# Will this change to a Trainium2 kernel pass its check?

The kernel runs 4 model parts in a row (falcon, t5enc, olmo, t5dec) on the 8 cores of one Trainium2 chip. It is written with Tile and Bass and kept as a source tree under src/, which a build step joins into one file. The check builds it, runs it in the instruction-level simulator with the race detector on, and compares the outputs with a reference. The source before the change passes.

## The change

~~~diff
--- a/src/common/constants.py
+++ b/src/common/constants.py
@@ -30,6 +30,7 @@
         self.nc.gpsimd.memset(self.masks[:], 0.0)
         mark(self, self.causal, base=0, pattern=[[-1, P]], step=1, value=MASKED, compare=ALU.is_ge)
     def make_late(self):
+        self.make_masks()
         self.nc.gpsimd.tensor_copy(self.identf[:], self.ident[:])
         self.nc.gpsimd.memset(self.ones[:], 1.0)
         self.nc.gpsimd.memset(self.ones8[:], 1.0)
--- a/src/falcon/attention.py
+++ b/src/falcon/attention.py
@@ -1,38 +1,40 @@
 from src.common.arena import view
-from src.common.hw import ALU, AX, BF, F32, MASKED, P, tokens
+from src.common.hw import ALU, BF, F32, MASKED, P, half_rows, tokens
 from src.common.planner import Later, act_us, mm_us
 from src.common.products import evacuate, transpose_blocks
 from src.common.routes import NEAR_ENGINES, other_die, same_die
 from src.common.softmax import exponents, mix_values, over_own_sums, reduce_sum
-from src.falcon.config import DH, HC, NB
+from src.falcon.config import DH, HC, NB, STRIP
 def plan_max(k, op, j, m8):
     nc = k.nc
     q, keys = tokens(j), (j + 1) * P
+    rest = max(0, keys - 512)
     m8a = k.tile("m8a", [P, HC], F32, bufs=2)
     maxed = []
     for pair in range(2):
-        for lo in range(0, keys, 512):
-            n = min(512, keys - lo)
+        for lo, n in ((0, rest), (rest, keys - rest)) if rest else ((0, keys),):
             s = [Later(lambda e=e: k.bank(f"s{e}")) for e in range(2)]
             def pe(pair=pair, lo=lo, n=n, s=s):
                 for e in range(2):
-                    out, rhs = s[e].open()[:, :n], k.ka[:, pair, e, lo : lo + n]
-                    nc.tensor.matmul(out, lhsT=k.qa[:, pair, e, q], rhs=rhs, start=True, stop=True)
-            deps = [k.q_done[j]] + [k.k_done[b] for b in range(lo // P, (lo + n) // P)] + k.ready_alibi
-            sc = op(f"s{pair}.{lo}", {"pe": (mm_us(n, 2), pe)}, deps, 0.5, opens=("s0", "s1"))
+                    rows, out = half_rows(e), s[e].open()[:, :n]
+                    rhs = k.ka[rows, pair, e, lo : lo + n]
+                    nc.tensor.matmul(out, lhsT=k.qa[rows, pair, e, q], rhs=rhs, start=True, stop=True)
+            deps = [k.q_done[j]] + [k.k_done[b] for b in range(lo // P, (lo + n) // P)] + k.ready_strips
+            sc = op(f"s{pair}.{lo}", {"pe": (mm_us(n), pe)}, deps, 0.5, opens=("s0", "s1"))
             last = lo + n == keys
             for e in range(2):
                 h = 2 * pair + e
-                def dve(h=h, e=e, lo=lo, n=n, s=s, last=last):
-                    if not last:
-                        nc.vector.tensor_reduce(m8a[:, h : h + 1], s[e][:, :n], axis=AX.X, op=ALU.max)
-                        return
-                    start, mask = m8a[:, h : h + 1] if lo else MASKED, k.consts.masks[:, 512 - n :]
+                def dve(h=h, e=e, n=n, s=s, last=last):
+                    strip, one = k.strips[h], slice(h, h + 1)
+                    alibi, result = (strip[:, STRIP - n :], m8) if last else (strip[:, :n], m8a)
+                    start = m8a[:, one] if last and rest else MASKED
                     k.junk.write(
                         lambda junk: reduce_sum(
-                            k, junk[:, :n], s[e][:, :n], mask, m8[:, h : h + 1], scale=1.0, start=start, op=ALU.max
+                            k, junk[:, :n], s[e][:, :n], alibi, result[:, one], scale=1.0, start=start, op=ALU.max
                         )
                     )
+                    if not last and j > 4:
+                        nc.vector.tensor_tensor(m8a[:, one], m8a[:, one], k.offsets[:, j, one], ALU.subtract)
                 d = op(f"max{h}.{lo}", {"dve": (0.1 + n / 960.0, dve)}, [sc], 0.1, closes=[(sc, f"s{e}")])
                 if last:
                     maxed.append(d)
@@ -46,18 +48,20 @@
         st = Later(lambda: k.bank("st", (P, 2, 4, P)))
         def pe(b0=b0, nb=nb, st=st):
             t = st.open()
-            for e in range(2):
-                for i in range(nb):
-                    b = b0 + i
-                    pairs = [(k.ka[:, pair, e, tokens(b)], k.qa[:, pair, e, q])]
-                    if b == j:
-                        pairs.append((k.consts.ident[:], k.mask_t[:]))
-                    k.products(t[:, e, i, :], pairs)
+            for i in range(nb):
+                for e in range(2):
+                    pairs = [(k.ka[:, pair, e, tokens(b0 + i)], k.qa[:, pair, e, q])]
+                    k.products(t[:, e, i, :], pairs, last=b0 + i < j, skip_group_check=b0 + i == j)
+            for n in range(2) if b0 + nb > j else ():
+                for e in range(2):
+                    rows, at = half_rows(e), 64 * (1 + e - n)
+                    mask = [(k.mask_k[rows, at : at + P], k.mask_q[rows, rows])]
+                    k.products(t[:, e, j - b0, half_rows(n)], mask, first=False, last=n == 1, skip_group_check=True)
         def act(b0=b0, nb=nb, st=st):
             t = pts.opened()
             exponents(k, t[:, :, b0 : b0 + nb, :], st[:, :, :nb, :], scale=0.125)
-        cost = mm_us(P, 2 * nb + (2 if b0 + nb > j else 0))
-        sc = op(f"st{pair}.{b0}", {"pe": (cost, pe)}, [start], 0.2, opens="st")
+        cost = mm_us(P, 2 * nb + (1 if b0 + nb > j else 0))
+        sc = op(f"st{pair}.{b0}", {"pe": (cost, pe)}, [start, *k.ready_alibi], 0.2, opens="st")
         exps.append(op(f"exp{pair}.{b0}", {"act": (act_us(2 * nb * P), act)}, [sc], 0.2, closes=[sc]))
         k.last_exp = exps[-1]
     return pts, exps
@@ -70,7 +74,8 @@
     small = Later(lambda: k.bank("pv", (P, 512), F32, name="small"))
     def cols():
         dst = mc[:].rearrange("p a (b c) -> p a b c", b=2)[:, :, ::-1, 0]
-        nc.vector.tensor_scalar(dst, m8[:].rearrange("p (a b) -> p a b", a=2), -1.0, None, ALU.mult)
+        maxima, offset = (t.rearrange("p (a b) -> p a b", a=2) for t in (m8[:], k.offsets[:, j, :]))
+        nc.vector.scalar_tensor_tensor(dst, maxima, -1.0, offset, op0=ALU.mult, op1=ALU.subtract)
     turned = lambda: view(small.tile, 0, [2, P])
     mixed = lambda: view(small.tile, 4 * P, [HC, DH + 1], F32)
     def turn_max():
--- a/src/falcon/config.py
+++ b/src/falcon/config.py
@@ -9,6 +9,7 @@
 FFC = FF // 4
 KF = FFC // P
 EPS = 1e-5
+STRIP = 512 + P
 HANDED = 3
 def input_shard_spec():
     return {
--- a/src/falcon/constants.py
+++ b/src/falcon/constants.py
@@ -1,9 +1,10 @@
 import numpy as np
 from src.common.hw import ACTF, ALU, BF, F32, KD, MASKED, P
+from src.common.constants import mark
 from src.common.planner import Later, mm_us
 from src.common.routes import share
 from src.common.stream import Load
-from src.falcon.config import HC, T
+from src.falcon.config import HC, NB, STRIP, T
 def plan_constants(k):
     nc, op = k.nc, k.op
     k.plan_warm = lambda name, count, after, prio: op(
@@ -68,7 +69,8 @@
     k.zero_rest = lambda after: k.zeroed.extend(piece(n, [after]) for n in range(4, 8))
 def plan_alibi(k, after):
     nc, op = k.nc, k.op
-    k.mask_t = k.tile("mask_t", [P, P], BF)
+    k.mask_k = k.tile("mask_k", [P, 2 * P], BF)
+    k.mask_q = k.tile("mask_q", [P, P], BF)
     slope = k.tile("slope", [P, HC], BF)
     k.m_cols = [k.tile(f"m_cols{n}", [P, 2, P], BF) for n in range(2)]
     rows = np.zeros((3, T), np.float32)
@@ -80,11 +82,11 @@
         for pair in range(2):
             k.stream.plain("gpsimd", k.ka[64:67, pair, 0, :], const[:, :])
             k.stream.plain("gpsimd", k.ka[0:3, pair, 1, :], const[:, :])
-    def mask_t():
-        nc.gpsimd.memset(k.mask_t[:], 0.0)
-        nc.gpsimd.affine_select(
-            k.mask_t[:], k.mask_t[:], pattern=[[1, P]], compare_op=ALU.is_ge, fill=MASKED, base=0, channel_multiplier=-1
-        )
+    def masks():
+        nc.gpsimd.memset(k.mask_k[:], 1.0)
+        mark(k, k.mask_k[:], base=-65, pattern=[[1, 2 * P]], step=-1, value=0.0, compare=ALU.is_ge)
+        nc.gpsimd.memset(k.mask_q[:], 0.0)
+        mark(k, k.mask_q[:], base=-1, pattern=[[1, P]], step=-1, value=MASKED, compare=ALU.is_ge)
     def columns():
         for mc in k.m_cols:
             nc.vector.memset(mc[:], 0.0)
@@ -104,11 +106,29 @@
     load = lambda: k.stream.plain("gpsimd", slope[:], k.ins["slope"][:].unsqueeze(0).broadcast_to((P, HC)))
     sl = op("slope", {"pool": (1.0, load)}, [k.ready_ident], prio=0.6, lag=3.0)
     kr = op("key_rows", {"pool": (2.4, key_rows)}, [*k.zeroed, after], prio=2, lag=3.0)
-    masks = (("mask_t", mask_t), ("masks", k.consts.make_masks))
-    ma = [op(name, {"pool": (1.6, make)}, [after], prio=2) for name, make in masks]
+    k.ready_strips = plan_strips(k, slope, [sl, after])
+    ma = op("masks", {"pool": (1.6, masks)}, [after], prio=4)
     co = op("m_cols", {"dve": (0.85, columns)}, [sl, after], prio=3)
     tu = op("turn_aux_c", {"pe": (0.2, turn)}, [co, k.ready_ident], prio=3, opens="acc")
     cc = op("aux_c", {"dve": (0.1, lambda: nc.vector.tensor_copy(col[:], consts[:]))}, [tu], prio=3, closes=[tu])
     fi = [op(f"fill_qa{p}{e}", {"dve": (0.5, fill(p, e))}, [cc, *k.zeroed], prio=3) for p in range(2) for e in range(2)]
-    k.ready_alibi = [kr, *ma, *fi]
+    k.ready_alibi = [kr, ma, *fi]
+def plan_strips(k, slope, deps):
+    pool = k.nc.gpsimd
+    k.strips = [k.at(f"strip{h}", [P, STRIP], F32, f"strip{h}") for h in range(HC)]
+    slope8, k.offsets = k.tile("slope8", [P, HC], F32), k.tile("offsets", [P, NB, HC], F32)
+    def steps():
+        pool.iota(k.strips[-1][:], pattern=[[1, STRIP]], base=0, channel_multiplier=0, allow_small_or_imprecise_dtypes=True)
+        pool.tensor_scalar(slope8[:], slope[:], 8.0, None, ALU.mult)
+    def offsets():
+        for j in range(NB):
+            pool.tensor_scalar(k.offsets[:, j, :], slope8[:], float(P * (j - 4)), None, ALU.mult)
+    def strip(h):
+        def run():
+            pool.tensor_scalar(k.strips[h][:], k.strips[-1][:], slope8[:, h : h + 1], None, ALU.mult)
+            mark(k, k.strips[h][:, STRIP - P :], base=0, pattern=[[-1, P]], step=1, value=MASKED, compare=ALU.is_ge)
+        return run
+    first = k.op("steps", {"pool": (0.9, steps)}, deps, prio=2)
+    rest = [k.op(f"strip{h}", {"pool": (1.2, strip(h))}, [first], prio=2 + h / 10) for h in range(HC)]
+    return [*rest, k.op("offsets", {"pool": (0.8, offsets)}, [first], prio=3)]
 
--- a/src/falcon/plan.py
+++ b/src/falcon/plan.py
@@ -10,9 +10,10 @@
     x2=80,
     mix_src=88,
     x=92, xn=100, h=108, w_qkv=124, v=148, ka=153, qa=161, pt=169, mix=181, junk=182,
+    mask_q=152.25, mask_k=152.5, strip0=184, strip1=186.5, strip2=200.75, strip3=203.25,
     w_up2=92, w_up3=108, w_down1=124, w_down2=140, recv=156, part=168, rest=181,
 )
-SHELVES = ((189, 201),)
+SHELVES = ((189, 200.75),)
 RINGS = dict(acc=(0, 1), s0=(2,), s1=(7,), st=(3,), pv=(5, 6))
 PLAN = Plan(PLACES, SHELVES, RINGS)
 SLOTS_UP = 2 * 2 + 3 * NS + 2
~~~

## Review

Nothing has been printed so far beyond the change itself, which moves the ALiBi bias of the row maximum into strips and adds six new entries to PLACES. What are TOP, LINE and the shelf packing rule in src/common/arena.py, and does a strip at 184, 186.5, 200.75 or 203.25 with 640 float columns stay within those limits?

~~~text
$ cat -n src/common/arena.py | sed -n '1,80p'
1	from src.common.hw import BF, F32, P, size_of, width
2	KB = 1024
3	SBUF_BYTES = 212_832
4	CONST_BYTES = 2_112
5	TOP = SBUF_BYTES - CONST_BYTES
6	BANKS, BANK_BYTES = 8, 2048
7	LINE = 32
8	def at_kb(kb):
9	    at = int(kb * KB)
10	    assert at == kb * KB and at % LINE == 0, kb
11	    return at
12	def lines(size):
13	    return -(-size // LINE) * LINE
14	class Arena:
15	    def __init__(self, sbuf, psum):
16	        self.sbuf, self.psum, self.rooms = sbuf, psum, []
17	    def tile(self, name, shape, dtype, at, limit=TOP):
18	        size = width(shape, dtype)
19	        assert 0 <= at and at + size <= limit, f"{name}: {at} + {size} is beyond {limit}"
20	        return self.sbuf.tile(list(shape), dtype, name=name, offset=at)
21	    def bank(self, index, shape=(P, 512), dtype=F32, name="bank"):
22	        assert 0 <= index and index * BANK_BYTES + width(shape, dtype) <= BANKS * BANK_BYTES, (name, index)
23	        return self.psum.tile(list(shape), dtype, name=name, offset=index * BANK_BYTES)
24	    def close(self):
25	        for room in self.rooms:
26	            stale = room.places.keys() - room.taken
27	            assert not stale, f"places that nobody took: {sorted(stale)}"
28	class Ring:
29	    def __init__(self, members):
30	        self.members, self.turn = list(members), -1
31	    def next(self):
32	        self.turn = (self.turn + 1) % len(self.members)
33	        return self.members[self.turn]
34	class Plan:
35	    def __init__(self, places, shelves=(), rings=None):
36	        self.places, self.shelves, self.rings = places, shelves, rings or {}
37	        for lo, hi in shelves:
38	            assert at_kb(lo) < at_kb(hi) <= TOP, (lo, hi)
39	class Room:
40	    def __init__(self, arena, plan):
41	        self.arena, self.plan, self.places = arena, plan, plan.places
42	        self.shelves = [[at_kb(lo), at_kb(hi)] for lo, hi in plan.shelves]
43	        self.rings = {name: Ring(banks) for name, banks in plan.rings.items()}
44	        self.shelved, self.turns, self.taken = {}, {}, set()
45	        arena.rooms.append(self)
46	    def _shelve(self, name, size):
47	        for shelf in self.shelves:
48	            if shelf[0] + size <= shelf[1]:
49	                shelf[0] += size
50	                return shelf[0] - size
51	        raise AssertionError(f"no shelf has {size} bytes for {name}: {self.shelves}")
52	    def tile(self, name, shape, dtype=BF, *, place=None, plus=0, bufs=1):
53	        size, key = lines(width(shape, dtype)), place or name
54	        self.taken.add(key)
55	        if key in self.places:
56	            at = at_kb(self.places[key]) + plus
57	            for lo, hi in self.plan.shelves:
58	                assert at + bufs * size <= at_kb(lo) or at >= at_kb(hi), f"{name} reaches into the shelf {lo}..{hi}"
59	        else:
60	            if key not in self.shelved:
61	                self.shelved[key] = self._shelve(key, bufs * size)
62	            at = self.shelved[key]
63	        if bufs > 1:
64	            at += self.turns.setdefault(key, Ring(range(bufs))).next() * size
65	        return self.arena.tile(name, shape, dtype, at)
66	    def bank(self, key, shape=(P, 512), dtype=F32, name=None):
67	        index = self.rings[key].next() if key in self.rings else key
68	        return self.arena.bank(index, shape, dtype, name or f"bank{index}")
69	def view(tile, offset, shape, dtype=BF):
70	    unit, size = size_of(tile.dtype), width([P, *shape], dtype)
71	    assert offset % unit == 0 and size % unit == 0, (offset, size)
72	    part = tile[:, offset // unit : (offset + size) // unit]
73	    if dtype != tile.dtype:
74	        part = part.bitcast(dtype)
75	    if len(shape) == 1:
76	        return part
77	    names = "abcd"[: len(shape)]
78	    return part.rearrange(f"p ({' '.join(names)}) -> p {' '.join(names)}", **dict(zip(names[1:], shape[1:])))
79	def flat(ap, keep=1):
80	    names = "abcdef"[: len(ap.shape)]
~~~

src/common/arena.py puts TOP at 210720 bytes; a strip is 640 times 4, or 2560 bytes, so the strip at 203.25 KB ends at 210688 and fits. The shelf shrinks by 256 bytes. Which tiles of src/falcon go to the shelf, and which are placed with k.at, and with what sizes?

~~~text
$ grep -rnE '\.tile\(|\.at\(|def at|Rotating|k\.junk|tile = ' src/falcon
src/falcon/output.py:8:    tiles = (k.at(place, [P, 8, DC], BF, f"y{s}", plus=plus) for s, (place, plus) in zip(range(NS), places))
src/falcon/output.py:10:    k.own = [k.at("mix_src", [P, DC], BF, f"own{s}", plus=s * KB) for s in range(HANDED)]
src/falcon/output.py:15:    cut, tile = slice(lo, lo + width), k.gathered[s]
src/falcon/layer.py:21:        slots = lambda place, shape: (self.at(place, shape, BF, f"{place}_{s}", plus=s * 4 * KB) for s in range(NS))
src/falcon/layer.py:22:        self.h_mid = self.lands(self.at("h", [P, 8, KD // 4 * P], BF, "h_mid", plus=8 * KB))
src/falcon/layer.py:23:        self.h_in = self.lands(self.at("h_in", [P, 8, KD // 2 * P], BF, "h_in"))
src/falcon/layer.py:28:    def attention_and_up(self):
src/falcon/layer.py:35:        self.junk = Unread(self.tc, [self.at("junk", [P, 512], BF, f"junk{n}", plus=n * KB) for n in range(2)])
src/falcon/layer.py:36:        mix_src = [self.at("mix_src", [P, 2, 2, P], BF, f"mix_src{s}", plus=s * KB) for s in range(NS)]
src/falcon/layer.py:57:        recv = (self.at("recv", [P, 3, DC], BF, f"recv{s}", plus=s * 3 * KB) for s in range(NS))
src/falcon/mlp.py:23:        hid = k.tile("hid0", [P, KF, P], BF)
src/falcon/mlp.py:25:        hid = k.at("h2", [P, KF, P], BF, f"hid{s}", plus=(s - 1) * 4 * KB)
src/falcon/mlp.py:49:    part = k.at("part", [P, width], BF, f"part{s}_{i}_{lo}", plus=((3 * s + i - 1) * DC + lo) * 2)
src/falcon/mlp.py:52:        done = {steps.at("copied", 1): [part, t], steps.at("products", 1): [k.hid[s], *k.w_down[i]]}
src/falcon/mlp.py:81:    rest = k.at("rest", [P, DC], F32, f"rest{s}", plus=s * 2 * KB)
src/falcon/constants.py:17:    raw = k.tile("ga_ba_raw", [P, 2, KD], BF)
src/falcon/constants.py:18:    ab = k.tile("ga_ba", [P, 2, KD], F32)
src/falcon/constants.py:26:        own = k.tile("ga_ba_" + tag, [P, 2, n], F32)
src/falcon/constants.py:38:    raw = k.tile("rows_" + names[0], [sum(count), P], BF)
src/falcon/constants.py:39:    out = k.tile("cols_" + names[0], [P, sum(count)], F32)
src/falcon/constants.py:57:    k.ka = k.at("ka", [P, 2, 2, T], BF, "ka")
src/falcon/constants.py:58:    k.qa = k.at("qa", [P, 2, 2, T], BF, "qa")
src/falcon/constants.py:71:    k.mask_t = k.tile("mask_t", [P, P], BF)
src/falcon/constants.py:72:    slope = k.tile("slope", [P, HC], BF)
src/falcon/constants.py:73:    k.m_cols = [k.tile(f"m_cols{n}", [P, 2, P], BF) for n in range(2)]
src/falcon/constants.py:99:    col = k.tile("aux_c_sb", [P, 2], F32)
src/falcon/attention.py:11:    m8a = k.tile("m8a", [P, HC], F32, bufs=2)
src/falcon/attention.py:31:                    k.junk.write(
src/falcon/attention.py:42:    pts = Later(lambda: k.at("pt", [P, 2, NB, P], BF, "pt", bufs=3))
src/falcon/attention.py:67:    m8 = k.tile("m8", [P, HC], F32, bufs=2)
src/falcon/attention.py:95:    mix = k.at("mix", [P, HC, DH], BF, "mix", bufs=2)
src/falcon/attention.py:97:        rec = k.tile("rec", [P, HC], F32, bufs=2)
src/falcon/qkv.py:16:            w = k.at("w_qkv", [P, size, FC], BF, f"{name}_sb{part}", plus=(8 * n + 4 * part) * KB)
src/falcon/qkv.py:23:    k.v = k.at("v", [P, NB, HC, DH + 1], BF, "v")
src/falcon/qkv.py:75:    x, ops = k.at("x", [P, D], BF, f"x{b}", plus=b * 4 * KB), []
src/falcon/qkv.py:86:    x = k.at("x_late", [P, D], BF, f"x{tag}", plus=plus)
src/falcon/qkv.py:98:    h0 = k.at("h", [P, 2, KD, P], BF, "h0")
src/falcon/qkv.py:113:        own = k.at("x_late", [P, n, P], BF, "own_" + tag, plus={"q": 8, "h": 10}[tag] * KB)
src/falcon/ln1.py:9:    out = k.tile(name, [P, 1], F32, bufs=3)
src/falcon/ln1.py:10:    ve = k.tile(name + "_ve", [P, 1], F32, bufs=3)
(50 lines in all)
~~~

The list shows mask_t on the shelf, and layer.py line 35 puts junk at 182 plus n KB, n being 0 or 1. Ops now in question: strip3 doubles as source of strips 0 to 2; fills may trail the maxima. How does src/falcon/attention.py order the max, turn_max and score ops against fills and ready_alibi?

~~~text
$ cat -n src/falcon/attention.py | sed -n '36,115p'
36	                d = op(f"max{h}.{lo}", {"dve": (0.1 + n / 960.0, dve)}, [sc], 0.1, closes=[(sc, f"s{e}")])
37	                if last:
38	                    maxed.append(d)
39	    return maxed
40	def plan_weights(k, op, j, pair, start):
41	    q = tokens(j)
42	    pts = Later(lambda: k.at("pt", [P, 2, NB, P], BF, "pt", bufs=3))
43	    exps = []
44	    for b0 in range(0, j + 1, 4):
45	        nb = min(4, j + 1 - b0)
46	        st = Later(lambda: k.bank("st", (P, 2, 4, P)))
47	        def pe(b0=b0, nb=nb, st=st):
48	            t = st.open()
49	            for e in range(2):
50	                for i in range(nb):
51	                    b = b0 + i
52	                    pairs = [(k.ka[:, pair, e, tokens(b)], k.qa[:, pair, e, q])]
53	                    if b == j:
54	                        pairs.append((k.consts.ident[:], k.mask_t[:]))
55	                    k.products(t[:, e, i, :], pairs)
56	        def act(b0=b0, nb=nb, st=st):
57	            t = pts.opened()
58	            exponents(k, t[:, :, b0 : b0 + nb, :], st[:, :, :nb, :], scale=0.125)
59	        cost = mm_us(P, 2 * nb + (2 if b0 + nb > j else 0))
60	        sc = op(f"st{pair}.{b0}", {"pe": (cost, pe)}, [start], 0.2, opens="st")
61	        exps.append(op(f"exp{pair}.{b0}", {"act": (act_us(2 * nb * P), act)}, [sc], 0.2, closes=[sc]))
62	        k.last_exp = exps[-1]
63	    return pts, exps
64	def plan_attention(k, j, mix_src):
65	    nc, q = k.nc, tokens(j)
66	    op = lambda name, ways, deps, prio, **how: k.op(f"att{j}.{name}", ways, deps, 10 + j + prio, f"att{j}", **how)
67	    m8 = k.tile("m8", [P, HC], F32, bufs=2)
68	    maxed = plan_max(k, op, j, m8)
69	    mc = k.m_cols[j % 2]
70	    small = Later(lambda: k.bank("pv", (P, 512), F32, name="small"))
71	    def cols():
72	        dst = mc[:].rearrange("p a (b c) -> p a b c", b=2)[:, :, ::-1, 0]
73	        nc.vector.tensor_scalar(dst, m8[:].rearrange("p (a b) -> p a b", a=2), -1.0, None, ALU.mult)
74	    turned = lambda: view(small.tile, 0, [2, P])
75	    mixed = lambda: view(small.tile, 4 * P, [HC, DH + 1], F32)
76	    def turn_max():
77	        small.open()
78	        transpose_blocks(k, turned(), [mc[:, pair, :] for pair in range(2)])
79	    def put(engine):
80	        for e, r in ((0, slice(64, 67)), (1, slice(0, 3))):
81	            evacuate(k, engine, k.qa[r, :, e, q], turned()[r])
82	    a = op("cols", {"dve": (0.1, cols)}, maxed, 0.3)
83	    b = op("turn_max", {"pe": (mm_us(P, 2), turn_max)}, [a], 0.1, opens="pv")
84	    c = op("aux_q", {"dve": (0.55, lambda: put("dve")), "act": (0.8, lambda: put("act"))}, [b], 0.1)
85	    pv_done = []
86	    for pair in range(2):
87	        pts, exps = plan_weights(k, op, j, pair, c)
88	        def weigh(pair=pair, pts=pts):
89	            for e in range(2):
90	                h = 2 * pair + e
91	                blocks = range(j + 1)
92	                mix_values(k, mixed()[:, h, :], (pts[:, e, b, :] for b in blocks), (k.v[:, b, h, :] for b in blocks))
93	        deps = [*exps, *(k.v_done[b] for b in range(j + 1))]
94	        pv_done.append(op(f"pv{pair}", {"pe": (mm_us(DH + 1, 2 * (j + 1)), weigh)}, deps, 0.0))
95	    mix = k.at("mix", [P, HC, DH], BF, "mix", bufs=2)
96	    def over_sums():
97	        rec = k.tile("rec", [P, HC], F32, bufs=2)
98	        over_own_sums(k, mix[:], mixed(), rec[:])
99	    def turn_mix():
100	        pairs = [mix[:, 2 * f : 2 * f + 2, :].rearrange("p h e -> p (h e)") for f in range(2)]
101	        transpose_blocks(k, turned(), pairs)
102	    def out(engine):
103	        for f in range(2):
104	            evacuate(k, engine, mix_src[:, j % 2, f, :], turned()[:, f, :], bias=k.vec("b_v", f))
105	    d = op("divide", {"dve": (0.75, over_sums)}, pv_done, 0.0)
106	    e = op("turn_mix", {"pe": (mm_us(P, 2), turn_mix)}, [d], 0.0)
107	    return op("mix", {"act": (0.6, lambda: out("act")), "dve": (0.5, lambda: out("dve"))}, [e], 0.0, closes=[b])
108	def plan_exchange_mix(k, s, mix_src, deps):
109	    def plan(rank):
110	        place = lambda to: k.mix_in[s][:, rank ^ to, :, :]
111	        lanes = [(NEAR_ENGINES, rank // 4, same_die(rank))]
112	        lanes += [(engines, 1 - rank // 4, cores) for engines, cores in other_die(rank)]
113	        return [(engines, mix_src[:, block], [(to, place(to)) for to in cores]) for engines, block, cores in lanes]
114	    send = lambda: k.ex.deliver(f"mix{s}", plan, [k.mix_in[s]], settle="late")
115	    return k.send(f"send_mix{s}", send, deps, 8, (8.0, 8.0, 10.0, 16.0)[s])
~~~

With attention.py in view, the other side is the alibi setup whose fills write qa rows. How do fill, columns and the op list at the end of src/falcon/constants.py write qa and m_cols, and with which priorities?

~~~text
$ cat -n src/falcon/constants.py | sed -n '80,116p'
80	        for pair in range(2):
81	            k.stream.plain("gpsimd", k.ka[64:67, pair, 0, :], const[:, :])
82	            k.stream.plain("gpsimd", k.ka[0:3, pair, 1, :], const[:, :])
83	    def mask_t():
84	        nc.gpsimd.memset(k.mask_t[:], 0.0)
85	        nc.gpsimd.affine_select(
86	            k.mask_t[:], k.mask_t[:], pattern=[[1, P]], compare_op=ALU.is_ge, fill=MASKED, base=0, channel_multiplier=-1
87	        )
88	    def columns():
89	        for mc in k.m_cols:
90	            nc.vector.memset(mc[:], 0.0)
91	            for at in (1, 2):
92	                dst = mc[:].rearrange("p a (b c) -> p a b c", b=2)[:, :, ::-1, at]
93	                nc.vector.tensor_scalar(dst, slope[:].rearrange("p (a b) -> p a b", a=2), 8.0, None, ALU.mult)
94	    consts = Later(lambda: k.bank("acc", (P, 2), F32, name="aux_c"))
95	    def turn():
96	        t, one = consts.open(), k.consts.ident[:, 0:1]
97	        for pair in range(2):
98	            nc.tensor.matmul(t[:, pair : pair + 1], lhsT=k.m_cols[0][:, pair, :], rhs=one, start=True, stop=True)
99	    col = k.tile("aux_c_sb", [P, 2], F32)
100	    def fill(pair, e):
101	        r = (slice(64, 67), slice(0, 3))[e]
102	        row = k.qa[r, pair, e, :]
103	        return lambda: nc.vector.tensor_scalar(row, row, col[r, pair : pair + 1], None, ALU.add)
104	    load = lambda: k.stream.plain("gpsimd", slope[:], k.ins["slope"][:].unsqueeze(0).broadcast_to((P, HC)))
105	    sl = op("slope", {"pool": (1.0, load)}, [k.ready_ident], prio=0.6, lag=3.0)
106	    kr = op("key_rows", {"pool": (2.4, key_rows)}, [*k.zeroed, after], prio=2, lag=3.0)
107	    masks = (("mask_t", mask_t), ("masks", k.consts.make_masks))
108	    ma = [op(name, {"pool": (1.6, make)}, [after], prio=2) for name, make in masks]
109	    co = op("m_cols", {"dve": (0.85, columns)}, [sl, after], prio=3)
110	    tu = op("turn_aux_c", {"pe": (0.2, turn)}, [co, k.ready_ident], prio=3, opens="acc")
111	    cc = op("aux_c", {"dve": (0.1, lambda: nc.vector.tensor_copy(col[:], consts[:]))}, [tu], prio=3, closes=[tu])
112	    fi = [op(f"fill_qa{p}{e}", {"dve": (0.5, fill(p, e))}, [cc, *k.zeroed], prio=3) for p in range(2) for e in range(2)]
113	    k.ready_alibi = [kr, *ma, *fi]
~~~

In src/falcon/attention.py lines 82 to 84, cols and aux_q depend on maxed; with the change maxed rests on ready_strips, so m_cols memset and fill_qa (constants.py lines 90 and 103) are ordered before them by emission order alone. How does src/common/planner.py pick ops, by prio or readiness? Does it put strip0, strip1 and strip2 ahead of strip3?

~~~text
$ cat -n src/common/planner.py | sed -n '1,80p'
1	from src.common.arena import lines
2	from src.common.hw import BF, width
3	from src.common.order import hold_back
4	from src.common.program import Layer
5	from src.common.stream import Load
6	SEM_US = 0.12
7	def mm_us(n, count=1):
8	    return count * max(n / 1950.0 + 0.0005, 0.026)
9	def act_us(n, scaled=False):
10	    return (0.27 if scaled else 0.18) + n / 1200.0
11	def dve_us(n, rate=1):
12	    return 0.07 + n / (960.0 * rate)
13	class Op:
14	    __slots__ = ("name", "ways", "deps", "prio", "opens", "closes", "lag", "end", "seq", "engine", "last", "pace")
15	    def __init__(self, name, ways, deps, prio, opens, closes, lag, seq, pace):
16	        self.name, self.ways, self.prio, self.lag = name, ways, prio, lag
17	        self.opens = (opens,) if isinstance(opens, str) else opens or ()
18	        self.closes = [c if isinstance(c, tuple) else (c, c.opens[0]) for c in closes]
19	        self.deps = [d for d in (*deps, pace) if d is not None]
20	        self.seq, self.end, self.engine, self.last, self.pace = seq, None, None, None, pace
21	class Planner:
22	    def __init__(self, tc, banks):
23	        self.tc, self.ops, self.clock = tc, [], {}
24	        self.slots = {tag: [0.0] * n for tag, n in banks.items()}
25	        self.turn = {tag: 0 for tag in banks}
26	    def op(self, name, ways, deps=(), prio=0, opens=None, closes=(), lag=SEM_US, pace=None):
27	        one = Op(name, ways, deps, prio, opens, list(closes), lag, len(self.ops), pace)
28	        self.ops.append(one)
29	        return one
30	    def _start(self, o, eng):
31	        ready = 0.0
32	        for d in o.deps:
33	            ready = max(ready, d.end + (d.lag if d.engine != eng else 0.0))
34	        for tag in o.opens:
35	            slot = self.slots[tag][self.turn[tag]]
36	            if slot is None:
37	                return None
38	            ready = max(ready, slot)
39	        return max(ready, self.clock.get(eng, 0.0))
40	    def _pick(self, avail):
41	        first, able = {}, {}
42	        for o in avail:
43	            found = [(s + cost, s, eng) for eng, (cost, _) in o.ways.items() if (s := self._start(o, eng)) is not None]
44	            if found:
45	                _, start, eng = min(found)
46	                able.setdefault(eng, []).append((start, o))
47	                first[eng] = min(first.get(eng, start), start)
48	        assert able, "planner: every available op waits for a PSUM bank, such as " + avail[0].name
49	        eng = min(first, key=first.get)
50	        start, o = min(
51	            ((start, o) for start, o in able[eng] if start <= first[eng] + 0.02), key=lambda so: (so[1].prio, so[1].seq)
52	        )
53	        return o, eng, start
54	    def run(self):
55	        waits, users, avail, held = {}, {}, [], {}
56	        for o in self.ops:
57	            pending = [d for d in o.deps if d.end is None]
58	            for d in pending:
59	                users.setdefault(d, []).append(o)
60	            if pending:
61	                waits[o] = len(pending)
62	            else:
63	                avail.append(o)
64	        self.ops = []
65	        while avail:
66	            o, eng, start = self._pick(avail)
67	            avail.remove(o)
68	            for tag in o.opens:
69	                turn = self.turn[tag]
70	                held[o, tag], self.slots[tag][turn] = turn, None
71	                self.turn[tag] = (turn + 1) % len(self.slots[tag])
72	            cost, emit = o.ways[eng]
73	            o.engine, o.end = eng, start + cost
74	            self.clock[eng] = o.end
75	            o.last = emit()
76	            if o.pace:
77	                hold_back(self.tc, o.last.ins, o.pace.last, "pacing")
78	            for opener, tag in o.closes:
79	                assert (opener, tag) in held, f"planner: {o.name} closes {opener.name}, which holds no bank"
80	                self.slots[tag][held.pop((opener, tag))] = o.end + SEM_US
~~~

src/common/planner.py lines 40 to 53 pick, per engine, the lowest prio among ops startable within 0.02 of the first, so strip0 to strip3 (2.0, 2.1, 2.2, 2.3) run in order and the source strip is overwritten last: closed. Which prios and banks in src/falcon/qkv.py compete with turn_aux_c and fill_qa?

~~~text
$ cat -n src/falcon/qkv.py | sed -n '12,84p'
12	    k.w_qkv, k.ready_w = {}, {}
13	    for n, (name, prio, parts) in enumerate((("w_k", 0.15, 2), ("w_q", 0.35, 1), ("w_v", 0.4, 1))):
14	        size, loads = KD // parts, []
15	        for part in range(parts):
16	            w = k.at("w_qkv", [P, size, FC], BF, f"{name}_sb{part}", plus=(8 * n + 4 * part) * KB)
17	            src = by_partition(k.ins[name][:, :])[:, part * size : (part + 1) * size, :]
18	            loads.append((w, k.load(f"{name}{part}", 1.0 / parts, lambda w=w, src=src: [Load(w, src)], prio=prio)))
19	        for half in range(2):
20	            w, op = loads[half * parts // 2]
21	            k.w_qkv[name, half] = w if parts == 2 else w[:, 8 * half : 8 * half + 8, :]
22	            k.ready_w[name, half] = op
23	    k.v = k.at("v", [P, NB, HC, DH + 1], BF, "v")
24	    k.op("v_ones", {"dve": (0.1, lambda: k.nc.vector.memset(k.v[:, :, :, DH], 1.0))}, prio=0)
25	def plan_kq(k, n, name, rhs, cols, deps, prio, after=None):
26	    scope = f"qkv{n}"
27	    bias, dst = {"w_k": ("b_k", k.ka), "w_q": ("b_q", k.qa)}[name]
28	    size = cols.stop - cols.start
29	    acc = Later(lambda: k.bank("acc", (P, 2, 256), name="kq"))
30	    step = 4 if size > P else 8
31	    def pe(f, lo):
32	        w = lambda d: k.w_qkv[name, d // 8][:, d % 8, tokens(f)]
33	        pairs = ((w(d), rhs(d)) for d in range(lo, lo + step))
34	        k.products(acc.opened()[:, f, :size], pairs, first=lo == 0, last=lo + step == KD)
35	    needs = lambda lo: [k.ready_w[name, lo // 8], *(deps[d] for d in range(lo, lo + step))]
36	    steps = [
37	        (f"{f}.{lo}", mm_us(size, step), lambda f=f, lo=lo: pe(f, lo), needs(lo))
38	        for f in range(2) for lo in range(0, KD, step)
39	    ]
40	    first, prev = k.sum_op(f"{name[2]}{n}", steps, prio, scope, "acc", after)
41	    k.last_pe = prev
42	    def out_of(engine, fs):
43	        def run():
44	            for f in fs:
45	                for e in range(2):
46	                    r = half_rows(e)
47	                    last = evacuate(k, engine, dst[r, f, e, cols], acc[r, f, :size], bias=k.vec(bias, f)[r])
48	            return last
49	        return run
50	    def out(name, fs, deps, closes=()):
51	        ways = {
52	            "act": (2 * len(fs) * act_us(size, True), out_of("act", fs)),
53	            "dve": (2 * len(fs) * (0.15 + dve_us(size)), out_of("dve", fs)),
54	        }
55	        if n < 2:
56	            del ways["dve"]
57	        return k.op(name, ways, [*deps, k.ready_vec[bias], *k.zeroed], 9, scope, closes=closes)
58	    if n < 2:
59	        half = out(f"{name[2]}{n}.out0", (0,), [prev])
60	        return out(f"{name[2]}{n}.out1", (1,), [prev, half], [first])
61	    return out(f"{name[2]}{n}.out", (0, 1), [prev], [first])
62	def plan_v(k, b, lhs, deps, prio, after=None, bank="acc"):
63	    scope = f"qkv{b // 2}"
64	    acc = Later(lambda: k.bank(bank, (P, FC), name="v_acc"))
65	    def pe(lo):
66	        pairs = ((lhs(d), k.w_qkv["w_v", d // 8][:, d % 8, :]) for d in range(lo, lo + 4))
67	        k.products(acc.opened()[:], pairs, first=lo == 0, last=lo + 4 == KD)
68	    needs = lambda lo: [k.ready_w["w_v", lo // 8], *(deps[d] for d in range(lo, lo + 4))]
69	    steps = [(lo, mm_us(FC, 4), lambda lo=lo: pe(lo), needs(lo)) for lo in range(0, KD, 4)]
70	    first, prev = k.sum_op(f"v{b}", steps, prio, scope, bank, after)
71	    out_of = lambda e: lambda: evacuate(k, e, k.v[:, b, :, 0:DH], acc[:].rearrange("p (h e) -> p h e", h=HC))
72	    ways = {"act": (act_us(FC), out_of("act")), "dve": (0.06 + dve_us(FC), out_of("dve"))}
73	    return k.op(f"v{b}.out", ways, [prev], 9, scope, closes=[first])
74	def plan_load_x(k, b, parts, prio):
75	    x, ops = k.at("x", [P, D], BF, f"x{b}", plus=b * 4 * KB), []
76	    for i in range(parts):
77	        c = slice(i * D // parts, (i + 1) * D // parts)
78	        src = k.ins["x"][tokens(b), c]
79	        if parts > 1:
80	            emit = lambda c=c, src=src: k.stream.plain("sync", x[:, c], src)
81	            ops.append(k.op(f"x{b}.{i}", {"sp": (0.5 / parts / 0.29, emit)}, prio=prio, lag=2.3))
82	        else:
83	            ops.append(k.load(f"x{b}", 0.5, lambda src=src: [Load(x, src)], prio=prio))
84	    return x, [ops[i * parts // 4] for i in range(4)]
~~~

qkv.py gives evacuations prio 9, below turn_aux_c and fill_qa at prio 3, so fills likely precede aux_q at 10.1 + j. Next is the mask arithmetic and the new strips: what are MASKED, half_rows, tokens and size_of in src/common/hw.py?

~~~text
$ grep -rnE 'MASKED|def |return|^P|ALU|DH|NB|^T\b|HC|FF|^D|DC|NS' src/common/hw.py
3:ALU, AX, ENG = mybir.AluOpType, mybir.AxisListType, mybir.EngineType
5:P = 128
6:D = 2048
11:MASKED = -(2.0**100)
13:DIE = ("core_b", "hbm")
14:def tokens(i):
15:    return slice(i * P, (i + 1) * P)
16:def half_rows(e):
17:    return slice(64 * e, 64 * e + 64)
18:def size_of(dtype):
19:    return mybir.dt.size(dtype)
20:def width(shape, dtype):
24:    return n
~~~

hw.py line 11 gives MASKED as minus 2 to the 100, so 64 of them stay finite: mask arithmetic closed. The strip maxima rest on reduce_sum, which receives scale, start and op. Does src/common/softmax.py add the strip to the scores and reduce with max into the float result column?

~~~text
$ cat -n src/common/softmax.py | sed -n '1,45p'
1	from src.common.hw import ACTF, ALU, AX, P
2	from src.common.products import times
3	def open_with_mask(layer, ps, heads=None, **how):
4	    mask = layer.consts.causal
5	    if heads:
6	        mask = mask.unsqueeze(1).to_broadcast([P, heads, P])
7	    return layer.products(ps, [(layer.consts.ident[:], mask)], last=False, **how)
8	def negated_row_max(layer, out, scores):
9	    layer.nc.vector.tensor_reduce(out=out, in_=scores, axis=AX.X, op=ALU.max, negate=True)
10	def reduce_sum(layer, out, in0, in1, result, *, scale, start, op):
11	    return layer.nc.vector.tensor_tensor_reduce(
12	        out=out, in0=in0, in1=in1, scale=scale, scalar=start, op0=ALU.add, op1=op, accum_out=result
13	    )
14	def exponents(layer, out, scores, *, scale=1.0, bias=0.0, sums=None):
15	    how = {} if sums is None else {"accum_out": sums}
16	    layer.nc.scalar.activation(out, scores, ACTF.Exp, scale=scale, bias=bias, **how)
17	def divide(layer, out, values, sums, rinv):
18	    layer.nc.vector.reciprocal(rinv, sums)
19	    times(layer, out, values, rinv.unsqueeze(2).broadcast_to(list(out.shape)))
20	def mix_values(layer, out, weights, values):
21	    return layer.products(out, zip(weights, values))
22	def over_own_sums(layer, out, mixed, rinv):
23	    width = mixed.shape[2] - 1
24	    divide(layer, out, mixed[:, :, 0:width], mixed[:, :, width], rinv)
~~~

softmax.py lines 10 to 13 confirm add then max. Within src/falcon, the memory hazards rest on what later tiles take 140 to 156 and 181 to 189. The shelf now ends at 200.75. Which tiles does the layer take, and how does it order the w_down loads against attention?

~~~text
$ cat -n src/falcon/layer.py | sed -n '14,75p'
14	class Falcon(Planned):
15	    def __init__(self, program, ins, out):
16	        super().__init__(program, ins, out, PLAN)
17	    def vec(self, name, i):
18	        tile, at = self.vectors[name]
19	        return tile[:, at + i : at + i + 1]
20	    def exchange_up(self):
21	        slots = lambda place, shape: (self.at(place, shape, BF, f"{place}_{s}", plus=s * 4 * KB) for s in range(NS))
22	        self.h_mid = self.lands(self.at("h", [P, 8, KD // 4 * P], BF, "h_mid", plus=8 * KB))
23	        self.h_in = self.lands(self.at("h_in", [P, 8, KD // 2 * P], BF, "h_in"))
24	        self.mix_in = self.lands(*slots("mix_in", [P, 8, 2, P]))
25	        self.h2 = self.lands(*slots("h2", [P, 4, 4, P]))
26	        self.st2 = self.lands(*self.numbered("st2_", NS, [P, 4, 6], F32))
27	        return self.block(SLOTS_UP)
28	    def attention_and_up(self):
29	        self.w_up, self.ready_up, self.w_down, self.ready_down = {}, {}, {}, {}
30	        self.hid, self.hid_ready, self.up_read = {}, {}, {}
31	        plan_constants(self)
32	        plan_zero_scores(self)
33	        plan_ln1_qkv(self)
34	        plan_loads_o(self)
35	        self.junk = Unread(self.tc, [self.at("junk", [P, 512], BF, f"junk{n}", plus=n * KB) for n in range(2)])
36	        mix_src = [self.at("mix_src", [P, 2, 2, P], BF, f"mix_src{s}", plus=s * KB) for s in range(NS)]
37	        mixed = [plan_attention(self, j, mix_src[j // 2]) for j in range(NB)]
38	        sent = [plan_exchange_mix(self, s, mix_src[s], mixed[2 * s : 2 * s + 2]) for s in range(NS)]
39	        stats = [plan_o_proj(self, s, sent[s]) for s in range(NS)]
40	        self.h2_in = [plan_ln2(self, s, stats[s]) for s in range(NS)]
41	        qkv = lambda b: [self.k_done[b], self.q_done[b], self.v_done[b], self.v_done[b + 1]]
42	        plan_load_w_up(self, 0, self.x_read, 1.3, pace=self.k_done[4])
43	        plan_load_w_up(self, 2, [*self.x2_ready, self.x_done[1]], 1.4, pace=self.k_done[4])
44	        plan_load_w_up(self, 3, qkv(0) + qkv(2), 1.5, pace=self.k_done[4])
45	        plan_load_w_up(self, 1, qkv(4) + qkv(6), 1.6)
46	        for s in range(NS):
47	            after = [self.last_exp]
48	            if s:
49	                after.append(self.settle(f"settle_h2_{s - 1}", "h2", self.h2_in[s - 1], 8.0, 8.5))
50	            plan_up(self, s, [self.h2_in[s], self.o_done[2]], after)
51	        plan_load_w_down(self, 1, qkv(6), 1.7, pace=self.hid_ready[1][1])
52	        plan_load_w_down(self, 2, mixed, 1.8)
53	        plan_load_w_down(self, 3, self.up_read[3][0:1], 1.9)
54	        plan_load_w_down(self, 0, self.up_read[3][1:2], 2.0)
55	        self.plan.run()
56	    def exchange_down(self):
57	        recv = (self.at("recv", [P, 3, DC], BF, f"recv{s}", plus=s * 3 * KB) for s in range(NS))
58	        self.recv = self.lands(*recv)
59	        make_output_tiles(self)
60	        return self.block(SLOTS_DOWN)
61	    def down(self):
62	        self.down_steps = Steps(self.tc, "down", SUMMED)
63	        for s in range(NS):
64	            for lo, width, ready in plan_down(self, s):
65	                plan_output(self, s, lo, width, ready)
66	        self.plan.run()
67	        return handed(self)
~~~

layer.py line 52 makes w_down2 depend on mixed: mask tiles closed there. Which tiles fill the shelf that now ends at 200.75?

~~~text
$ grep -rnE '\btile\(|numbered\(|plan_vectors\(k, \(|^(D|T|NS|NB|HC|DH|DC|FFC|KF|FF|FC) ?=|, (NS|NB|HC|DH|DC|FC|T) =|plan_ln1_block\(' src/falcon
src/falcon/config.py:3:HEADS, DH = 32, 64
src/falcon/config.py:4:NB = T // P
src/falcon/config.py:5:NS = 4
src/falcon/config.py:6:HC = 4
src/falcon/config.py:7:FC = HC * DH
src/falcon/config.py:8:DC = D // 4
src/falcon/config.py:9:FFC = FF // 4
src/falcon/config.py:10:KF = FFC // P
src/falcon/layer.py:26:        self.st2 = self.lands(*self.numbered("st2_", NS, [P, 4, 6], F32))
src/falcon/mlp.py:23:        hid = k.tile("hid0", [P, KF, P], BF)
src/falcon/constants.py:17:    raw = k.tile("ga_ba_raw", [P, 2, KD], BF)
src/falcon/constants.py:18:    ab = k.tile("ga_ba", [P, 2, KD], F32)
src/falcon/constants.py:26:        own = k.tile("ga_ba_" + tag, [P, 2, n], F32)
src/falcon/constants.py:38:    raw = k.tile("rows_" + names[0], [sum(count), P], BF)
src/falcon/constants.py:39:    out = k.tile("cols_" + names[0], [P, sum(count)], F32)
src/falcon/constants.py:71:    k.mask_t = k.tile("mask_t", [P, P], BF)
src/falcon/constants.py:72:    slope = k.tile("slope", [P, HC], BF)
src/falcon/constants.py:73:    k.m_cols = [k.tile(f"m_cols{n}", [P, 2, P], BF) for n in range(2)]
src/falcon/constants.py:99:    col = k.tile("aux_c_sb", [P, 2], F32)
src/falcon/attention.py:11:    m8a = k.tile("m8a", [P, HC], F32, bufs=2)
src/falcon/attention.py:67:    m8 = k.tile("m8", [P, HC], F32, bufs=2)
src/falcon/attention.py:97:        rec = k.tile("rec", [P, HC], F32, bufs=2)
src/falcon/qkv.py:101:        xn, normed = plan_ln1_block(k, b, x[b], loaded[b], b, after=after)
src/falcon/qkv.py:112:        xn, normed = plan_ln1_block(k, tag, x[tag], loaded[tag], prio, chunks=n, after=after)
src/falcon/qkv.py:123:    plan_vectors(k, ("b_k", "b_q", "b_v"), 0.5, 0.9, k.ready_ident, at[KD - 1])
src/falcon/qkv.py:145:    plan_vectors(k, ("b_up", "g_m", "b_m"), 8.2, 8.2, k.k_done[2], k.q_done[4])
src/falcon/ln1.py:9:    out = k.tile(name, [P, 1], F32, bufs=3)
src/falcon/ln1.py:10:    ve = k.tile(name + "_ve", [P, 1], F32, bufs=3)
src/falcon/ln1.py:15:def plan_ln1_block(k, tag, x, loaded, prio, chunks=KD, after=None):
src/falcon/ln1.py:17:    st = k.tile("ln1_st", [P, 4, 6], F32, bufs=2)
src/falcon/ln1.py:18:    mv = k.tile("ln1_mv", [P, 2], F32, bufs=2)
src/falcon/oproj.py:18:    k.b_down = k.tile("b_down", [P, DC], BF)
src/falcon/oproj.py:54:    mv = k.tile("ln2_mv", [P, 2], F32, bufs=2)
src/falcon/oproj.py:57:    xn = k.tile("ln2_xn", [P, DC], BF, bufs=2)
~~~

The listed shelf tiles fit: the change removes 256 and adds 160 bytes, while hid0 (4096), ln2_xn (2048), m_cols and b_down (1024 each) lead the list. How do the docs describe tiles at overlapping offsets, and a matmul group whose first half of columns is read without stop?

~~~text
$ grep -rnE 'overlap.*(tile|offset|alloc)|skip_group_check|accumulation group|pending group|stop=|without stop|zero region' docs
(library or docs, not printed)
~~~

The grep pointed to docs/trainium-docs/memories/02-psum.md lines 105 to 169 and to 02-tile.md line 48: tiles placed by offset may overlap, and Tile holds back the first write of such a tile until every tile that was written there before has been used for the last time. Block j is started last in each bank, so its bits survive. Does a skipped group leave an open group that the simulator rejects on reading or restart?

~~~text
$ cat -n docs/trainium-docs/memories/02-psum.md | sed -n '156,214p'
(library or docs, not printed)
~~~

02-psum.md lines 156 to 169 show that in the simulator a matmul with skip_group_check=True opens no group, and that start=True clears earlier bits in its whole bank on the 32-partition quadrants its output touches; block j starts last, so masks add onto set bits. Line 187 warns of different row tiles on one bank; here row half e keeps to its own bank, so that hazard is closed. The hazards read through resolve in favour of the change, with the fill order likely rather than proven.

## Verdict

1. The change takes the ALiBi bias out of the max matmuls, adds it from strips on DVE, splits the causal mask over row halves, and places six new tiles.
2. Memory: TOP is 210720 (arena.py line 5); strip3 ends at 210688. k.v is 8*4*65*2 = 4160 bytes from 148 KB, below mask_q. w_down2 depends on mixed (layer.py line 52); 02-tile.md line 48 says Tile adds waits for overlapping tiles.
3. The source strip3 is overwritten last: prios 2.0 to 2.3 on pool (planner.py lines 49 to 52).
4. Values: the last segment's strip is the true bias minus slope8*128*(j-4); the first segment subtracts that offset and cols restores it.
5. Masks: each future key receives 1 to 64 times -(2^100), finite; others receive zero. Block j starts last in each bank, so masks add onto set bits; skipped matmuls open no group (02-psum.md line 169). Row half e stays in its own bank.
6. Weightiest and still open: m_cols, turn_aux_c and fill_qa no longer precede cols and aux_q by dependency. Prio 3 against 10 or more, and the strips' pool time (0.9 + 4*1.2), likely keep fills first; the emission order itself was not seen.

Forecast: passes.

## The check

~~~text
tile_stack_falcon_t5_olmo_t5dec_b.py: 49 modules, 3298 lines
Relative error of output 0 in the simulator: 4.741e-03
Relative error of output 1 in the simulator: 6.350e-03
Relative error of output 2 in the simulator: 7.200e-03
Relative error of output 3 in the simulator: 8.160e-03
1 passed
~~~

## What the pass rests on

The check passed, with errors up to 8.160e-03. The emission order of strip3 after strip0 to strip2 rests on prio 2 + h / 10 in src/falcon/constants.py. How is the slope input defined per core?

~~~text
$ grep -rnE 'slope|2 \+ h / 10|2\.0 ?\*\*' src
src/common/hw.py:11:MASKED = -(2.0**100)
src/falcon/config.py:17:        "b_q": (ALL8,), "b_k": (ALL8,), "b_v": (ALL8,), "slope": (ALL8,),
src/falcon/constants.py:74:    slope = k.tile("slope", [P, HC], BF)
src/falcon/constants.py:95:                nc.vector.tensor_scalar(dst, slope[:].rearrange("p (a b) -> p a b", a=2), 8.0, None, ALU.mult)
src/falcon/constants.py:106:    load = lambda: k.stream.plain("gpsimd", slope[:], k.ins["slope"][:].unsqueeze(0).broadcast_to((P, HC)))
src/falcon/constants.py:107:    sl = op("slope", {"pool": (1.0, load)}, [k.ready_ident], prio=0.6, lag=3.0)
src/falcon/constants.py:109:    k.ready_strips = plan_strips(k, slope, [sl, after])
src/falcon/constants.py:116:def plan_strips(k, slope, deps):
src/falcon/constants.py:119:    slope8, k.offsets = k.tile("slope8", [P, HC], F32), k.tile("offsets", [P, NB, HC], F32)
src/falcon/constants.py:122:        pool.tensor_scalar(slope8[:], slope[:], 8.0, None, ALU.mult)
src/falcon/constants.py:125:            pool.tensor_scalar(k.offsets[:, j, :], slope8[:], float(P * (j - 4)), None, ALU.mult)
src/falcon/constants.py:128:            pool.tensor_scalar(k.strips[h][:], k.strips[-1][:], slope8[:, h : h + 1], None, ALU.mult)
src/falcon/constants.py:132:    rest = [k.op(f"strip{h}", {"pool": (1.2, strip(h))}, [first], prio=2 + h / 10) for h in range(HC)]
~~~

The lines show slope as an input sharded over all 8 cores, without its values, and line 132 as where strip prio is set. The patch reverses that one pool order and keeps every dependency. Does strip3, scaled in place before strip0 to strip2 copy from it, ruin the output?

In src/falcon/constants.py strip3 holds the raw iota that strip0, strip1 and strip2 scale, and it is then scaled and masked in place. The four ops share just the dependency on steps, so no dependency puts strip3 last; the planner's key (prio, seq) does, and prio, here 2 + h / 10, comes first in it. With falling prio, strip3 goes first. The other strips then carry slope8 of head 3 as a second factor. Where that is above 1, likely on core 0, their maxima are far too high, weights underflow and sums become zero.

~~~diff
--- a/src/falcon/constants.py
+++ b/src/falcon/constants.py
@@ -129,6 +129,6 @@
             mark(k, k.strips[h][:, STRIP - P :], base=0, pattern=[[-1, P]], step=1, value=MASKED, compare=ALU.is_ge)
         return run
     first = k.op("steps", {"pool": (0.9, steps)}, deps, prio=2)
-    rest = [k.op(f"strip{h}", {"pool": (1.2, strip(h))}, [first], prio=2 + h / 10) for h in range(HC)]
+    rest = [k.op(f"strip{h}", {"pool": (1.2, strip(h))}, [first], prio=2 - h / 10) for h in range(HC)]
     return [*rest, k.op("offsets", {"pool": (0.8, offsets)}, [first], prio=3)]
 
~~~

The build should succeed and the race detector should stay silent; the outputs likely contain NaN or inf, because the row maxima of heads 0 to 2 on core 0 are likely so overestimated that the weight sums are zero.

~~~text
tile_stack_falcon_t5_olmo_t5dec_b.py: 49 modules, 3298 lines
E   concourse.bass_interp.WorkerFailure: Worker process crashed during simulation: 1 (exit code 1), 2 (exit code 1)
E   Worker 1 raised bass_rust.NonfiniteError: rec_1011 has 24576 nonfinite elements, 75%
E   caused by RuntimeError: in instruction I-1013: OpDebugInfo(OpDebugInfoData { op_name: None, tensorizer_id: None, filename: Some("tile_stack_falcon_t5_olmo_t5dec_b.py"), lineno: Some(494), bass_funcname: Some("common_products__times"), kernel_name: Some("test_tile_stack_falcon_t5_olmo_t5dec_b:timed_kernel/att0"), 
E   (The other workers' errors are in this exception's `raised`, and on stderr.)
1 failed
~~~

## Why

In src/falcon/constants.py strip3 first holds the iota values from which strip0, strip1 and strip2 are scaled, and is then scaled and masked in place. The four ops share one dependency, steps; among ops startable within 0.02 of the first, the planner takes the lowest prio, so 2 + h / 10 ranks strip3 last. With that prio the check passed. With 2 - h / 10 as the single change, workers 1 and 2 crashed; worker 1 reported rec_1011 75% nonfinite in att0, a share that fits three of four heads. The runs print no emission order and do not isolate the newly placed tiles, the split mask or fill_qa before aux_q. In these two runs, scaling the shared source strip in place held with that op ranked after its readers, and failed with it ranked before them.

Read before the verdict: src/common/arena.py:1-80, src/falcon/attention.py:36-115, src/falcon/constants.py:80-116, src/common/planner.py:1-80, src/falcon/qkv.py:12-84, src/common/softmax.py:1-45, src/falcon/layer.py:14-75, docs/trainium-docs/memories/02-psum.md:156-214.
